# Will this change to a Trainium2 kernel pass its check?

The kernel runs 3 model parts in a row (electra, cnx2, lstm) on the 8 cores of one Trainium2 chip. It is written with Tile and Bass and kept as a source tree under src/, which a build step joins into one file. The check builds it, runs it in the instruction-level simulator with the race detector on, and compares the outputs with a reference. The source before the change passes.

## The change

~~~diff
--- a/src/lstm/config.py
+++ b/src/lstm/config.py
@@ -18,7 +18,7 @@
     "lstm_w_mdown": (None, SPLIT),
     "lstm_b_mdown": (SPLIT,),
 }
-CHUNKS = ((0, 4), (4, 4), (8, 3), (11, 1))
+CHUNKS = ((0, 4), (4, 4), (8, 2), (10, 2))
 BANKS = {"prepare": (5, 6), "gates": (0, 1), "proj": (2, 3), "flip": (4,), "up": (5,), "down": (6,)}
 def slot(kt):
     j, t = divmod(kt, 3)
--- a/src/lstm/tail.py
+++ b/src/lstm/tail.py
@@ -50,11 +50,7 @@
     yield
     for m in range(HT):
         up(env, i, m)
-        if n > 32:
-            env.exchange.gather(t("hall")[:, :, m, :], t("hid")[:, m, :], "R p n -> S p R n")
-            yield
-    if n == 32:
-        env.exchange.gather(t("hall")[:], t("hid")[:], "R p m n -> S p R m n")
+        env.exchange.gather(t("hall")[:, :, m, :], t("hid")[:, m, :], "R p n -> S p R n")
         yield
     ys = env.arena.turn(BANKS["down"], [n, OWN], name="ldown")
     bias_row(env, ys[:], n, env.tile("l_bdown")[:])
--- a/src/schedule.py
+++ b/src/schedule.py
@@ -46,7 +46,7 @@
     y1 = env.dram["y1"] = env.nc.dram_tensor("y1_rows", [384, 768], BF16)
     y2 = env.dram["y2"] = env.nc.dram_tensor("y2_rows", [384, 1536], BF16)
     names = ["l_xin", "l_trail", "l_rows", *(f"l_{t}_{i}" for i in range(len(CHUNKS)) for t in ("all_stats", "hin", "hall"))]
-    env.exchange.open(3 + STEPS + 1 + sum(4 if steps == 1 else 6 for _, steps in CHUNKS), [env.tile(n)[:] for n in names] + [env.dram["y0"][:, :], y1[:, :], y2[:, :]], stream="lstm")
+    env.exchange.open(3 + STEPS + 1 + 6 * len(CHUNKS), [env.tile(n)[:] for n in names] + [env.dram["y0"][:, :], y1[:, :], y2[:, :]], stream="lstm")
 def next_round(env):
     env.exchange.close()
     open_second_round(env)
~~~

## Review

The diff changes CHUNKS in src/lstm/config.py, the gathers in src/lstm/tail.py and the exchange count in src/schedule.py. This look reads src/lstm/tail.py around the hunk: which tiles do the gathers read and write, and what follows them in the tail?

~~~text
$ cat -n src/lstm/tail.py | sed -n '1,80p'
1	from src.common.env import ACT, ALU
2	from src.common.norms import inverse_root
3	from src.common.pipeline import accumulate
4	from src.common.transposes import flip
5	from src.common.vectors import column
6	from src.lstm.config import BANKS, CHUNKS, EPS, HT, KT, OWN, SEQ, slot
7	from src.lstm.plan import HID
8	def tiles(env, i):
9	    return lambda name: env.tile(f"l_{name}_{i}")
10	def bias_row(env, ps, n, bias):
11	    env.nc.tensor.matmul(ps, lhsT=env.tile("ones")[0:1, :n], rhs=bias, start=True, stop=False)
12	class Projection:
13	    def __init__(self, env):
14	        self.env, self.ps = env, None
15	    def step(self, i):
16	        env, nc = self.env, self.env.nc
17	        first, steps = next(c for c in CHUNKS if c[0] <= i < sum(c))
18	        if i == first:
19	            self.ps = env.arena.turn(BANKS["proj"], [steps * SEQ, OWN], name="proj")
20	        out = self.ps[(i - first) * SEQ : (i - first + 1) * SEQ, :]
21	        bias_row(env, out, SEQ, env.tile("l_bo")[:])
22	        for kt in range(KT):
23	            q, b = slot(kt)
24	            nc.tensor.matmul(out, lhsT=env.tile("l_trail")[:, i + 1, q, b, :], rhs=env.tile("l_wo")[:, kt, :], start=False, stop=kt == KT - 1)
25	def up(env, i, m):
26	    nc, t, n, w, cols = env.nc, tiles(env, i), CHUNKS[i][1] * SEQ, env.tile("l_up"), env.tile("l_hid_cols")
27	    ps = env.arena.turn(BANKS["up"], [128, n], name="lup")
28	    pairs = [(w[:, kt, m * 128 : (m + 1) * 128], t("hin")[:, kt, :]) for kt in range(KT)]
29	    relu = lambda: nc.scalar.activation(t("hid")[:, m, :], ps[:], ACT.Relu, bias=column(env, "l_hid", HID, "lstm_b_mup")[:, m : m + 1])
30	    with env.pipes["side"].section(f"up_{i}_{m}") as s:
31	        full = s.fill(ps, accumulate(ps[:], pairs), [w, t("hin")])
32	        s.run("scalar", relu, [t("hid"), cols], [full], empties=[ps])
33	def tail(env, i, ps):
34	    nc, t, (first, steps) = env.nc, tiles(env, i), CHUNKS[i]
35	    n, rows = steps * SEQ, slice(first * SEQ, (first + steps) * SEQ)
36	    nc.vector.tensor_tensor(t("z")[:], ps[:], t("res")[:], ALU.add)
37	    nc.vector.bn_stats(t("stats")[:], t("z")[:])
38	    env.exchange.gather(t("all_stats")[:], t("stats")[:], "R p c -> S p R c")
39	    yield
40	    small, zn, znT, out = t("small"), t("zn"), t("znT"), t("hin")
41	    nc.vector.bn_aggr(small[:, 0:2], t("all_stats")[:].rearrange("p r c -> p (r c)"))
42	    inverse_root(env, small[:, 2:3], small[:, 1:2], EPS)
43	    nc.vector.tensor_scalar(zn[:], t("z")[:], small[:, 0:1], small[:, 2:3], op0=ALU.subtract, op1=ALU.mult)
44	    nc.vector.tensor_tensor(zn[:], zn[:], env.tile("l_g")[:n, :], ALU.mult)
45	    nc.vector.tensor_tensor(t("znb")[:], zn[:], env.tile("l_b")[:n, :], ALU.add)
46	    flip(env, znT[:, 0:1, :], [t("znb")[:, 0:128]], BANKS["flip"], nc.vector.tensor_copy)
47	    flip(env, znT[0:64, 1:2, :], [t("znb")[:, 128:192]], BANKS["flip"], nc.vector.tensor_copy)
48	    pairs = [(out[:, 0:8, :], znT[:, 0, :]), (out[:, 8:12, :], znT[0:64, 1, :])]
49	    env.exchange.send(pairs, out[:], repeat="R (b u) n -> S (R u) b n", sizes={"u": 16})
50	    yield
51	    for m in range(HT):
52	        up(env, i, m)
53	        if n > 32:
54	            env.exchange.gather(t("hall")[:, :, m, :], t("hid")[:, m, :], "R p n -> S p R n")
55	            yield
56	    if n == 32:
57	        env.exchange.gather(t("hall")[:], t("hid")[:], "R p m n -> S p R m n")
58	        yield
59	    ys = env.arena.turn(BANKS["down"], [n, OWN], name="ldown")
60	    bias_row(env, ys[:], n, env.tile("l_bdown")[:])
61	    for m in range(HT):
62	        for r in range(8):
63	            nc.tensor.matmul(ys[:], lhsT=t("hall")[:, r, m, :], rhs=env.tile("l_down")[:, HT * r + m, :], start=False, stop=(m, r) == (HT - 1, 7))
64	        if m < HT - 1:
65	            yield
66	    nc.vector.tensor_tensor(t("y")[:], ys[:], t("z")[:], ALU.add)
67	    if i == len(CHUNKS) - 1:
68	        env.exchange.gather(env.tile("l_rows")[:], t("y")[:], "R p c -> S p R c")
69	        nc.sync.dma_start(out=env.outs[2][rows, :].rearrange("p (r c) -> p r c", r=8), in_=env.tile("l_rows")[:])
70	        return
71	    every = env.dram["y2"]
72	    env.exchange.gather(every[rows, :].rearrange("p (r c) -> p r c", r=8), t("y")[:], "R p c -> S p R c")
73	    yield
74	    nc.sync.dma_start(out=env.outs[2][rows, :], in_=every[rows, :])
~~~

The tail printed: line 54 gathers each column block m from hid into hall, lines 59-66 hold the ldown bank ys across yields, lines 67-70 pick the last chunk by index. The import at line 6 points to src/lstm/config.py. What are SEQ, HT, BANKS and CHUNKS there, in full?

~~~text
$ cat -n src/lstm/config.py | sed -n '1,40p'
1	D, GATES, SEQ, STEPS, OWN = 1536, 4, 32, 12, 192
2	GROUPS, WIDE, SLIM = 4, 48, 16
3	KT = 12
4	XK = 6
5	HIDDEN, MINE = 3072, 384
6	HT = MINE // 128
7	EPS = 1e-5
8	SPLIT = ("core_a", "core_b", "hbm")
9	SHARDS = {
10	    "lstm_h0": (None, SPLIT),
11	    "lstm_c0": (None, SPLIT),
12	    "lstm_w_o": (None, SPLIT),
13	    "lstm_b_o": (SPLIT,),
14	    "lstm_g_m": (SPLIT,),
15	    "lstm_b_m": (SPLIT,),
16	    "lstm_w_mup": (None, SPLIT),
17	    "lstm_b_mup": (SPLIT,),
18	    "lstm_w_mdown": (None, SPLIT),
19	    "lstm_b_mdown": (SPLIT,),
20	}
21	CHUNKS = ((0, 4), (4, 4), (8, 3), (11, 1))
22	BANKS = {"prepare": (5, 6), "gates": (0, 1), "proj": (2, 3), "flip": (4,), "up": (5,), "down": (6,)}
23	def slot(kt):
24	    j, t = divmod(kt, 3)
25	    return (2 * j + t, 0) if t < 2 else (2 * j, 1)
~~~

The tail printed: it is a generator whose yields split it into parts, and the diff changes chunk sizes that set those yields. This search follows the names CHUNKS, Projection and tail: which lines of src/ use them, and which file drives the generator?

~~~text
$ grep -rnE 'CHUNKS|Projection|\btail\(|STEPS|weave|interleave' src
src/electra/chain.py:4:from src.common.weave import run_all
src/cnx2/emit.py:4:from src.lstm.config import CHUNKS, OWN as UNITS, SEQ
src/cnx2/emit.py:19:    for i, (first, steps) in enumerate(CHUNKS):
src/schedule.py:13:from src.common.weave import Side
src/schedule.py:22:from src.lstm.config import CHUNKS, SHARDS as L_SHARDS, STEPS
src/schedule.py:48:    names = ["l_xin", "l_trail", "l_rows", *(f"l_{t}_{i}" for i in range(len(CHUNKS)) for t in ("all_stats", "hin", "hall"))]
src/schedule.py:49:    env.exchange.open(3 + STEPS + 1 + sum(4 if steps == 1 else 6 for _, steps in CHUNKS), [env.tile(n)[:] for n in names] + [env.dram["y0"][:, :], y1[:, :], y2[:, :]], stream="lstm")
src/lstm/chain.py:6:from src.lstm.config import CHUNKS, STEPS
src/lstm/chain.py:8:    side, projection = env.side, tail.Projection(env)
src/lstm/chain.py:18:    names = [f"tail {c}" for c in range(len(CHUNKS))]
src/lstm/chain.py:20:    for i in range(STEPS):
src/lstm/chain.py:23:        if i + 1 < STEPS:
src/lstm/chain.py:27:            for c, (first, steps) in enumerate(CHUNKS):
src/lstm/chain.py:29:                    side.add(names[c], tail.tail(env, c, projection.ps))
src/lstm/chain.py:35:    projection.step(STEPS - 1)
src/lstm/chain.py:36:    side.add(names[-1], tail.tail(env, len(CHUNKS) - 1, projection.ps))
src/lstm/config.py:1:D, GATES, SEQ, STEPS, OWN = 1536, 4, 32, 12, 192
src/lstm/config.py:21:CHUNKS = ((0, 4), (4, 4), (8, 3), (11, 1))
src/lstm/tail.py:6:from src.lstm.config import BANKS, CHUNKS, EPS, HT, KT, OWN, SEQ, slot
src/lstm/tail.py:12:class Projection:
src/lstm/tail.py:17:        first, steps = next(c for c in CHUNKS if c[0] <= i < sum(c))
src/lstm/tail.py:26:    nc, t, n, w, cols = env.nc, tiles(env, i), CHUNKS[i][1] * SEQ, env.tile("l_up"), env.tile("l_hid_cols")
src/lstm/tail.py:33:def tail(env, i, ps):
src/lstm/tail.py:34:    nc, t, (first, steps) = env.nc, tiles(env, i), CHUNKS[i]
src/lstm/tail.py:67:    if i == len(CHUNKS) - 1:
src/lstm/plan.py:3:from src.lstm.config import CHUNKS, GATES, HT, KT, MINE, OWN, SEQ, STEPS, WIDE, XK
src/lstm/plan.py:24:    "l_trail": ([128, STEPS + 1, 8, 2, SEQ], BF16, "c_fold_1", "l_tail"),
src/lstm/plan.py:28:for i, (_, steps) in enumerate(CHUNKS):
src/lstm/plan.py:44:PLAN[f"l_rows"] = ([CHUNKS[-1][1] * SEQ, 8, OWN], BF16, "c_fold_1", "l_tail")
~~~

HT is 384 // 128 = 3, SEQ is 32, and BANKS gives down the lone bank 6 and up bank 5, both also in prepare. The search pointed to src/lstm/chain.py lines 8 to 36, which add the tails to a side. Which step starts each tail, and what is run when a chunk's first or last step comes?

~~~text
$ cat -n src/lstm/chain.py | sed -n '1,45p'
1	from src.cnx2 import emit
2	from src.common.warm import warm
3	from src.electra import emit as e_emit
4	from src.electra.config import SECOND
5	from src.lstm import recur, tail
6	from src.lstm.config import CHUNKS, STEPS
7	def run(env):
8	    side, projection = env.side, tail.Projection(env)
9	    emit.hand_over(env)
10	    side.finish("electra b")
11	    env.stream.advance("l_xin")
12	    side.finish("lstm prepare")
13	    side.add("cnx2 emit", emit.emit(env))
14	    side.add("electra emit b", e_emit.emit(env, SECOND))
15	    side.add("unpack", emit.unpack(env))
16	    warm(env, 6)
17	    side.go("unpack")
18	    names = [f"tail {c}" for c in range(len(CHUNKS))]
19	    ps = recur.drive(env, 0)
20	    for i in range(STEPS):
21	        recur.step(env, i, ps)
22	        side.go("unpack", 1)
23	        if i + 1 < STEPS:
24	            ps = recur.drive(env, i + 1)
25	        if i > 0:
26	            projection.step(i - 1)
27	            for c, (first, steps) in enumerate(CHUNKS):
28	                if first + steps == i:
29	                    side.add(names[c], tail.tail(env, c, projection.ps))
30	        if i in (0, 1, 2, 3):
31	            side.go("cnx2 emit" if i < 2 else "electra emit b")
32	        warm(env, 1 if any(n in side.stages for n in names) else 6)
33	        side.share(names, 2)
34	    warm(env, 6)
35	    projection.step(STEPS - 1)
36	    side.add(names[-1], tail.tail(env, len(CHUNKS) - 1, projection.ps))
37	    side.race()
~~~

The search also showed src/schedule.py line 13 importing Side from src.common.weave, the class behind the side that runs the tails. How does Side order several added generators, and how many tails can be between two yields at one time?

~~~text
$ cat -n src/common/weave.py | sed -n '1,50p'
1	DONE = object()
2	def run_all(stage):
3	    for _ in stage:
4	        pass
5	class Side:
6	    def __init__(self):
7	        self.stages = {}
8	    def add(self, name, stage):
9	        assert name not in self.stages, name
10	        self.stages[name] = stage
11	    def go(self, name, quanta=1):
12	        for _ in range(quanta):
13	            if name not in self.stages:
14	                return
15	            if next(self.stages[name], DONE) is DONE:
16	                del self.stages[name]
17	    def finish(self, *names):
18	        for name in names:
19	            while name in self.stages:
20	                self.go(name)
21	    def share(self, names, quanta):
22	        for name in names:
23	            while quanta and name in self.stages:
24	                self.go(name)
25	                quanta -= 1
26	    def race(self):
27	        while self.stages:
28	            for name in reversed([*self.stages]):
29	                self.go(name)
~~~

The search pointed to src/lstm/plan.py lines 28 and 44, which size tiles from CHUNKS. Which offsets, regions and lifetimes do hall, hid, hin, rows and the other chunk tiles get, and do they change with chunks of two steps?

~~~text
$ cat -n src/lstm/plan.py | sed -n '1,60p'
1	from src.common.env import BF16, F32
2	from src.common.vectors import rows_plan
3	from src.lstm.config import CHUNKS, GATES, HT, KT, MINE, OWN, SEQ, STEPS, WIDE, XK
4	HID = [("lstm_b_mup", 1)]
5	PLAN = rows_plan("l_hid", HID, MINE, "c_load", "l_tail")
6	PLAN |= {
7	    "l_xin": ([128, 8, XK, 48], BF16, "c_fold_1", "l_recur"),
8	    "l_x": ([128, XK, 384], BF16, "c_fold_1", "l_recur"),
9	    "l_in": ([128, XK, GATES, OWN], BF16, "c_load", "l_recur"),
10	    "l_in2": ([128, XK, GATES, OWN], BF16, "c_load", "c_fold_1"),
11	    "l_back": ([128, KT, GATES, OWN], BF16, "c_load", "l_recur"),
12	    "l_bin": ([1, GATES, OWN], BF16, "c_load", "l_recur"),
13	    "l_wo": ([128, KT, OWN], BF16, "c_load", "l_tail"),
14	    "l_bo": ([1, OWN], BF16, "c_load", "l_tail"),
15	    "l_up": ([128, KT, MINE], BF16, "c_load", "l_tail"),
16	    "l_down": ([128, 8 * HT, OWN], BF16, "c_load", "l_tail"),
17	    "l_bdown": ([1, OWN], BF16, "c_load", "l_tail"),
18	    "l_g": ([128, OWN], BF16, "c_load", "l_tail"),
19	    "l_b": ([128, OWN], BF16, "c_load", "l_tail"),
20	    "l_c0": ([128, WIDE], BF16, "c_load", "c_fold_1"),
21	    "l_gc": ([128, 2, WIDE], F32, "c_load", "l_recur"),
22	    "l_h": ([128, 64], BF16, "c_load", "l_recur"),
23	    "l_hT": ([128, 2, 64], BF16, "c_load", "l_recur"),
24	    "l_trail": ([128, STEPS + 1, 8, 2, SEQ], BF16, "c_fold_1", "l_tail"),
25	    "l_act": ([128, 3, WIDE], F32, "l_recur", "l_recur"),
26	    "l_tmp": ([128, 3, WIDE], F32, "l_recur", "l_recur"),
27	}
28	for i, (_, steps) in enumerate(CHUNKS):
29	    n = steps * SEQ
30	    PLAN |= {
31	        f"l_res_{i}": ([n, OWN], BF16, "c_fold_1", "l_tail"),
32	        f"l_z_{i}": ([n, OWN], F32, "l_recur", "l_tail"),
33	        f"l_stats_{i}": ([n, 6], F32, "l_recur", "l_tail"),
34	        f"l_all_stats_{i}": ([n, 8, 6], F32, "c_fold_1", "l_tail"),
35	        f"l_small_{i}": ([n, 4], F32, "l_recur", "l_tail"),
36	        f"l_zn_{i}": ([n, OWN], F32, "l_recur", "l_tail"),
37	        f"l_znb_{i}": ([n, OWN], BF16, "l_recur", "l_tail"),
38	        f"l_znT_{i}": ([128, 2, n], BF16, "l_recur", "l_tail"),
39	        f"l_hin_{i}": ([128, KT, n], BF16, "c_fold_1", "l_tail"),
40	        f"l_hid_{i}": ([128, HT, n], BF16, "l_recur", "l_tail"),
41	        f"l_hall_{i}": ([128, 8, HT, n], BF16, "c_fold_1", "l_tail"),
42	        f"l_y_{i}": ([n, OWN], BF16, "l_recur", "l_tail"),
43	    }
44	PLAN[f"l_rows"] = ([CHUNKS[-1][1] * SEQ, 8, OWN], BF16, "c_fold_1", "l_tail")
45	STAGES = ["l_recur", "l_tail"]
~~~

Side.race takes one part per stage from newest to oldest (weave.py lines 26-29), share gives two parts a step to the oldest tail first, and plan.py lines 28-44 give each chunk its own tiles. By tail.py lines 36-66 tails 2 and 3 now both have nine or so parts, so their ldown tiles may overlap in bank 6. The arena.turn of line 59 leads on: what does it do to a bank's earlier tile when a new one is asked for?

~~~text
$ cat -n src/common/arena.py | sed -n '1,75p'
1	import concourse.bass as bass
2	from src.common.env import BF16, F32
3	SBUF_BYTES = 207 * 1024
4	BANK_BYTES = 2048
5	BANKS = 8
6	SIZE = {BF16: 2, F32: 4}
7	def width(shape, dtype):
8	    n = SIZE[dtype]
9	    for d in shape[1:]:
10	        n *= d
11	    return -(-n // 32) * 32
12	def lay_out(plan, order):
13	    at = {stage: i for i, stage in enumerate(order)}
14	    placed, offsets = [], {}
15	    for name, (shape, dtype, first, last) in sorted(plan.items(), key=lambda kv: (-width(*kv[1][:2]), kv[0])):
16	        a, b, w = at[first], at[last], width(shape, dtype)
17	        assert a <= b, name
18	        busy = sorted((lo, hi) for lo, hi, c, d in placed if not (d < a or b < c))
19	        spot = 0
20	        for lo, hi in busy:
21	            if spot + w <= lo:
22	                break
23	            spot = max(spot, hi)
24	        offsets[name] = spot
25	        placed.append((spot, spot + w, a, b))
26	        assert spot + w <= SBUF_BYTES, f"{name}: SBUF is full at {spot + w}"
27	    return offsets, max(hi for _, hi, _, _ in placed)
28	class Arena:
29	    def __init__(self, tc, stack, plan, order):
30	        self.plan, self.tiles, self.lasting = plan, {}, {}
31	        self.offsets, self.used = lay_out(plan, order)
32	        self.sbuf = stack.enter_context(tc.tile_pool(name="arena", bufs=1))
33	        self.psum = stack.enter_context(tc.tile_pool(name="banks", bufs=1, space=bass.MemoryType.PSUM))
34	        self.turns = {}
35	    def tile(self, name):
36	        if name not in self.tiles:
37	            shape, dtype, _, _ = self.plan[name]
38	            self.tiles[name] = self.sbuf.tile(list(shape), dtype, name=name, tag=name, offset=self.offsets[name])
39	        return self.tiles[name]
40	    def bank(self, at, shape, dtype=F32, name="bank"):
41	        assert at * BANK_BYTES + width(shape, dtype) <= BANKS * BANK_BYTES
42	        return self.psum.tile(list(shape), dtype, name=f"{name}_{at}", tag=f"{name}_{at}_{self.count()}", offset=at * BANK_BYTES)
43	    def fixed(self, key, at, shape, dtype=F32):
44	        if key not in self.lasting:
45	            self.lasting[key] = self.bank(at, shape, dtype, name=key)
46	        return self.lasting[key]
47	    def count(self):
48	        self.turns["n"] = self.turns.get("n", 0) + 1
49	        return self.turns["n"]
50	    def turn(self, banks, shape, dtype=F32, name="turn"):
51	        k = self.turns[banks] = self.turns.get(banks, -1) + 1
52	        return self.bank(banks[k % len(banks)], shape, dtype, name)
~~~

Arena.turn (arena.py lines 50-52) calls bank, which at lines 40-42 makes a tile with a fresh tag at the fixed offset bank times 2048, and nothing in those lines releases the old one. Two ldown tiles at offset 6 times 2048 may thus be open together. What does the Tile library do with overlapping offsets and with the release of the older tile?

~~~text
$ grep -rnE 'overlap|offset: .*None|slot.*release|def release|released|pending.*tile|deadlock' lib/concourse/tile.py
(library or docs, not printed)
~~~

In lib/concourse/tile.py the search pointed to line 93, on slot state and a scheduling deadlock, and to line 2735, on pools in tile_pool_trace.rs; neither states what an overlapping offset does to an open tile. The tile call in arena.py line 42 passes offset. Where in the docs is offset described for a pool's tile, with the rule for the tiles it overlaps?

~~~text
$ grep -rnE '(offset=|offset:|`offset`|overlapping).*|waits? (for|on) (the )?release|implicit(ly)? release|release_tile|auto.?release' docs
(library or docs, not printed)
~~~

In docs/trainium-docs/programming-models/02-tile.md the search pointed to lines 48-65, on tiles placed with an offset. What happens there to an older tile that is used again after a newer one has been written to the same bytes?

~~~text
$ cat -n docs/trainium-docs/programming-models/02-tile.md | sed -n '44,70p'
(library or docs, not printed)
~~~

Line 48 of that page says that a tile placed with an offset waits, at its first write, for the last use of the tiles written before it on its bytes; lines 44-70 do not say whether ready instructions may pass a blocked one. The name tc.manual_schedule stood in docs/SKILL.md line 167. Does src/ set the schedule order, and by which call?

~~~text
$ grep -rnE 'manual_schedule|TileContext|priority|tc\.schedule|scheduler|in_order|reuse_waits' src
src/schedule.py:61:    with tc.manual_schedule():
~~~

The search gave one line, src/schedule.py line 61, which opens tc.manual_schedule. Whether the tensor engine can pass tail 2's first ldown matmul while it waits turns on that call. What do the docs state about the instruction order under manual_schedule, and about a slot wait there?

~~~text
$ grep -rnE manual_schedule docs/trainium-docs/programming-models/02-tile.md
(library or docs, not printed)
~~~

Line 184 of 02-tile.md answers: under manual_schedule without an engine list every engine keeps the written order, and Tile still adds data waits. Part 6 of tails 3 and 2 both come in the sixth race round, so two ldown tiles are open in bank 6. Placement with the new sizes, the emit.py code and the extent of the schedule.py region were not read and stay open. Does the check stop there?

## Verdict

1. Change: CHUNKS ends (8, 2), (10, 2). Tail 3 loses the short path, whose lone yield followed the single gather, and tail 2 starts at step 10.
2. Count: per tail, stats, send, three hall gathers and y make 6; the new open reserves 6 per chunk. Closed by tail.py 38-72.
3. Projection: chunks alternate banks 2 and 3 (arena.py 50-52), and each tail gets its own ps as argument (chain.py 29, 36). No further proj turn on the same bank follows before the tails read them.
4. Tail 1 takes parts 1 at step 8, 2-3 at step 9, 4-5 at step 10, 6-7 at step 11 (share, quota 2). Tail 2 gets none before race.
5. Race runs newest first. Before, tail 3 opened ldown in round 4 and finished it in round 6, ahead of tail 2's part 6. Tail 1 closes its ldown in round 1.
6. Now tails 3 and 2 both reach part 6 in round 6. Tail 3 opens bank 6 and yields at line 65; tail 2 then opens bank 6. Its bias matmul must wait for tail 3's last use, the vector add of line 66 in round 8, which needs tail 3's later matmuls, written behind that bias matmul on the tensor engine.
7. Written order holds inside manual_schedule (schedule.py 61), which likely encloses this chain, so the waits form a cycle. This risk weighs most: deadlock.
8. Open: SBUF placement and emit.py, unread.

Forecast: deadlock.

## The check

~~~text
tile_stack_electra_cnx2_lstm.py: 37 modules, 1341 lines
E   concourse.bass_interp.DeadlockException: Deadlock detected!
E   Tile ldown_6_3871 (needed by I-3872, InstMatmult from src/lstm/tail.py:11) is waiting for a slot of tag 'ldown_6_145' of pool 'banks' (bufs=1); live tiles on the bytes of that tag's free slots: ldown_6_3861.
E   If tiles on the same bytes must be live at the same time, give one of them other bytes, for example with offset= or a larger ring window.
Core 0 deadlocked waiting for tile slot ldown_6_3871 (space=PSUM, bytes=262144, tag=Some("ldown_6_145_banks_98")) in I-3872
(cores stuck: [0]; every core's waits and its program are in check.log)
1 failed
~~~

## Finding the cause

The message confirms the cycle: tile ldown_6_3871 waits in tail.py line 11 for bank 6 while ldown_6_3861 is still live. One possible cure is a second bank for ldown that no open tile holds. Which banks do the other modules use, by arena.turn, fixed, bank or a BANKS table?

~~~text
$ grep -rnE 'BANKS|arena\.(turn|fixed|bank)\(|banks=|fixed\(' src
src/electra/project.py:15:    ps = env.arena.turn(PROJECT["qk"], [128, part.cols], name="qk")
src/electra/project.py:22:    ps = env.arena.bank(PROJECT["v"], [128, KEYS, 64], name="v")
src/electra/rows.py:15:    ps = env.arena.bank(part.banks["out"], [128, K, n], name="out")
src/electra/rows.py:31:    ps = env.arena.turn(part.banks["up"], [128, GROUP, n], name="up")
src/electra/rows.py:45:    ps, last = env.arena.bank(part.banks["down"], [128, K, n], name="down"), (KH - 1, K - 1)
src/electra/attend.py:7:        ps = env.arena.turn(part.banks["scores"], [128, 2, 512], name="scores")
src/electra/attend.py:14:    row = env.arena.bank(part.banks["row"], [1, part.tiles, 128], name="maxrow")
src/electra/attend.py:22:        ps = env.arena.turn(part.banks["keys"], [128, part.cols], name="keys")
src/electra/attend.py:31:        ps = env.arena.turn(part.banks["mix"], [n, 4, 65], name="mix")
src/cnx2/config.py:16:BANKS = {"prepare": (5, 6), "piece": (0, 1, 2), "sums": (3, 4), "up": (0, 1, 2), "total": 3, "down": (0, 1, 2, 3, 4)}
src/cnx2/mlp.py:1:from src.cnx2.config import BANKS, CT, HALO, HIDDEN, HT, OWN, PADDED, PIECES, POS, WIN
src/cnx2/mlp.py:15:    ps = [env.arena.turn(BANKS["up"], [128, 8, OWN], name="up") for _ in range(HT)]
src/cnx2/mlp.py:37:    ps = env.arena.bank(BANKS["total"], [128, 8 * HT], name="total")
src/cnx2/mlp.py:52:        banks = [env.arena.turn(BANKS["down"], [128, n], name="down") for _ in piece]
src/cnx2/conv.py:1:from src.cnx2.config import BANKS, EPS, OWN, PIECES, TAPS
src/cnx2/conv.py:5:    return ColumnNorm(env, f"c_n_{b}", BANKS["sums"], chan(env, f"g_a{b}"), EPS)
src/cnx2/conv.py:9:    u = env.arena.turn(BANKS["piece"], [128, len(piece), OWN], name="conv")
src/cnx2/fold.py:1:from src.cnx2.config import BANKS, CT, HALO, OWN, PIECES
src/cnx2/fold.py:8:    ps = env.arena.turn(BANKS["piece"], [128, len(piece), got.shape[3]], name="fold")
src/cnx2/load.py:1:from src.cnx2.config import BANKS, CHANNEL, CT, HALO, HID, POS, TAPS
src/cnx2/load.py:24:    vectors.turn(env, "c_chan", BANKS["prepare"])
src/cnx2/load.py:26:    vectors.turn(env, "c_hid", BANKS["prepare"])
src/cnx2/load.py:36:    vectors.add_through(env, hid(env, f"b_up{b}"), env.tile(f"c_up_{b}"), chan(env, f"b_a{b}", "bf"), BANKS["prepare"])
src/common/warm.py:6:    nc, ps = env.nc, env.arena.fixed("junk", JUNK_BANK, [128, 512], F32)
src/common/warm.py:10:    ps, ones = env.arena.fixed("junk", JUNK_BANK, [128, 512], F32), env.tile("ones")
src/common/warm.py:13:    nc, ps, tick = env.nc, env.arena.fixed("junk", JUNK_BANK, [128, 512], F32), env.tile("tick")
src/common/arena.py:5:BANKS = 8
src/common/arena.py:41:        assert at * BANK_BYTES + width(shape, dtype) <= BANKS * BANK_BYTES
src/common/arena.py:43:    def fixed(self, key, at, shape, dtype=F32):
src/common/transposes.py:5:    ps = env.arena.turn(banks, [width, len(blocks), n + n % 2], BF16, name="flip")
src/common/vectors.py:32:    ps = env.arena.turn(banks, [128, tiles], name="bias")
src/common/norms.py:38:                self.mean = self.env.arena.turn(self.banks, [128, n], name="mean")
src/common/norms.py:47:        v = env.arena.turn(self.banks, [n, 1], name="var")
src/common/norms.py:55:        self.rstd = env.arena.turn(self.banks, [128, n], name="rstd")
src/lstm/recur.py:2:from src.lstm.config import BANKS, GATES, GROUPS, KT, SEQ, WIDE, XK, slot
src/lstm/recur.py:13:    ps = env.arena.turn(BANKS["gates"], [128, GATES, WIDE], name="gates")
src/lstm/config.py:22:BANKS = {"prepare": (5, 6), "gates": (0, 1), "proj": (2, 3), "flip": (4,), "up": (5,), "down": (6,)}
src/lstm/tail.py:6:from src.lstm.config import BANKS, CHUNKS, EPS, HT, KT, OWN, SEQ, slot
src/lstm/tail.py:19:            self.ps = env.arena.turn(BANKS["proj"], [steps * SEQ, OWN], name="proj")
src/lstm/tail.py:27:    ps = env.arena.turn(BANKS["up"], [128, n], name="lup")
(45 lines in all)
~~~

The list cut at 40 of 45 lines shows lstm gates on banks 0 and 1, proj on 2 and 3, flip on 4, up on 5, and a fixed junk tile in warm.py whose bank number was not shown. Which bank is JUNK_BANK, and which banks do the electra tables hold?

~~~text
$ grep -rnE 'JUNK_BANK =|JUNK_BANK,? .*=|PROJECT =|banks=|"(scores|keys|mix|row|out|up|down|qk)": |BANKS\["(gates|flip|down|prepare)"\]' src
src/electra/config.py:28:PROJECT = {"flip": (0, 1, 2), "qk": (3, 4), "v": 5, "vectors": (5, 6)}
src/cnx2/config.py:16:BANKS = {"prepare": (5, 6), "piece": (0, 1, 2), "sums": (3, 4), "up": (0, 1, 2), "total": 3, "down": (0, 1, 2, 3, 4)}
src/cnx2/mlp.py:52:        banks = [env.arena.turn(BANKS["down"], [128, n], name="down") for _ in piece]
src/cnx2/load.py:24:    vectors.turn(env, "c_chan", BANKS["prepare"])
src/cnx2/load.py:26:    vectors.turn(env, "c_hid", BANKS["prepare"])
src/cnx2/load.py:36:    vectors.add_through(env, hid(env, f"b_up{b}"), env.tile(f"c_up_{b}"), chan(env, f"b_a{b}", "bf"), BANKS["prepare"])
src/common/warm.py:2:JUNK_BANK = 7
src/lstm/recur.py:13:    ps = env.arena.turn(BANKS["gates"], [128, GATES, WIDE], name="gates")
src/lstm/config.py:22:BANKS = {"prepare": (5, 6), "gates": (0, 1), "proj": (2, 3), "flip": (4,), "up": (5,), "down": (6,)}
src/lstm/tail.py:46:    flip(env, znT[:, 0:1, :], [t("znb")[:, 0:128]], BANKS["flip"], nc.vector.tensor_copy)
src/lstm/tail.py:47:    flip(env, znT[0:64, 1:2, :], [t("znb")[:, 128:192]], BANKS["flip"], nc.vector.tensor_copy)
src/lstm/tail.py:55:    ys = env.arena.turn(BANKS["down"], [n, OWN], name="ldown")
src/lstm/load.py:30:    return {"in": w_in, "small": small, "back": back, "out": out, "up": up, "down": down}
src/lstm/load.py:35:    vectors.turn(env, "l_hid", BANKS["prepare"])
~~~

A bank in the gates pair is a candidate only if recur writes and reads it no later than its last step. This read of src/lstm/recur.py, which the search named at line 13, asks when each gates tile is opened and last used.

~~~text
$ cat -n src/lstm/recur.py | sed -n '1,70p'
1	from src.common.env import ACT, ALU
2	from src.lstm.config import BANKS, GATES, GROUPS, KT, SEQ, WIDE, XK, slot
3	def share_first(env):
4	    env.nc.vector.transpose(env.tile("l_hT")[:, 0, :], env.tile("l_h")[:])
5	    send(env, 0)
6	def send(env, i):
7	    out = env.tile("l_trail")[:, i].rearrange("p q b s -> p q (b s)")
8	    env.exchange.gather(out, env.tile("l_hT")[:, i % 2, :], "R (q u) c -> S (R u) q c", sizes={"u": 16})
9	def spots(ps):
10	    return [(ps[SEQ * j : SEQ * (j + 1)], slice(WIDE * j, WIDE * (j + 1))) for j in range(GROUPS)]
11	def drive(env, i):
12	    nc, x, w_in, b_in = env.nc, env.tile("l_x"), env.tile("l_in"), env.tile("l_bin")
13	    ps = env.arena.turn(BANKS["gates"], [128, GATES, WIDE], name="gates")
14	    for out, cols in spots(ps):
15	        nc.tensor.matmul(out, lhsT=env.tile("ones")[0:1, :SEQ], rhs=b_in[:, :, cols], start=True, stop=False)
16	    for k in range(XK):
17	        for out, cols in spots(ps):
18	            nc.tensor.matmul(out, lhsT=x[:, k, i * SEQ : (i + 1) * SEQ], rhs=w_in[:, k, :, cols], start=False, stop=False)
19	    return ps
20	def step(env, i, ps):
21	    nc, trail, back = env.nc, env.tile("l_trail"), env.tile("l_back")
22	    for kt in range(KT):
23	        q, b = slot(kt)
24	        for out, cols in spots(ps):
25	            nc.tensor.matmul(out, lhsT=trail[:, i, q, b, :], rhs=back[:, kt, :, cols], start=False, stop=kt == KT - 1)
26	    act, gc, tmp, h, hT = (env.tile(f"l_{n}") for n in ("act", "gc", "tmp", "h", "hT"))
27	    nc.scalar.activation(act[:, 0:2], ps[:, 0:2], ACT.Sigmoid)
28	    nc.scalar.activation(gc[:, 0], ps[:, 2], ACT.Tanh)
29	    nc.scalar.activation(act[:, 2], ps[:, 3], ACT.Sigmoid)
30	    nc.vector.tensor_tensor(tmp[:, 0:2], act[:, 0:2], gc[:], ALU.mult)
31	    nc.vector.tensor_tensor(gc[:, 1], tmp[:, 0], tmp[:, 1], ALU.add)
32	    nc.scalar.activation(tmp[:, 2], gc[:, 1], ACT.Tanh)
33	    nc.vector.tensor_tensor(h[:, :WIDE], act[:, 2], tmp[:, 2], ALU.mult)
34	    nc.vector.transpose(hT[:, (i + 1) % 2, :], h[:])
35	    send(env, i + 1)
~~~

Chain.py adds the cnx2 and electra emits and unpack to the same side, and src/cnx2/emit.py line 19 loops over CHUNKS. Does emit there use a PSUM bank while the tails run, and does it depend on the chunk sizes?

~~~text
$ cat -n src/cnx2/emit.py | sed -n '1,60p'
1	import concourse.bass as bass
2	from src.cnx2.config import CT, OWN
3	from src.common.transposes import flip
4	from src.lstm.config import CHUNKS, OWN as UNITS, SEQ
5	def hand_over(env):
6	    env.exchange.gather(env.tile("l_xin")[:], env.tile("c_y")[:], "R p k c -> S p R k c")
7	def unpack(env):
8	    x = env.tile("l_x")[:].rearrange("p k (r c) -> p k r c", c=OWN)
9	    for r in range(8):
10	        env.nc.vector.tensor_copy(x[:, :, r, :], env.tile("l_xin")[:, r, :, :])
11	        yield
12	def emit(env):
13	    nc, y, rows, every = env.nc, env.tile("c_y"), env.tile("c_rows"), env.dram["y1"]
14	    flip(env, rows[:].rearrange("p (k c) -> p k c", c=128), [y[:, k, :] for k in range(CT)], (5, 6), nc.scalar.copy)
15	    env.exchange.gather(every[:, :], rows[:], "R p c -> S (R p) c")
16	    yield
17	    nc.sync.dma_start(out=env.outs[1][:, :], in_=every[:, :])
18	    cols = bass.ds(env.ranks["sync"] % 4 * UNITS, UNITS)
19	    for i, (first, steps) in enumerate(CHUNKS):
20	        nc.sync.dma_start(out=env.tile(f"l_res_{i}")[:], in_=every[first * SEQ : (first + steps) * SEQ, cols])
21	    yield
~~~

The lines read answer that JUNK_BANK is 7; drive opens a gates tile in bank 0 or 1 and the step of the same number uses it, in the next pass of the loop except for step 0 (recur.py 13-29, chain.py 19-24), with no drive past STEPS; emit.py's one flip, in its first part, takes a bank of the pair (5, 6). Electra's emit was not read and stays open. Does the check pass with ldown turning between banks 6 and 0?

The message names ldown_6_3871, wanted by the bias matmul of tail.py line 11 while ldown_6_3861 is live on bank 6. With CHUNKS ending (8, 2), (10, 2), tail 3 now takes the three-gather path, so its ldown opens in its sixth part instead of its fourth. Tail 2, which starts at step 10 but gets no part before the race because tail 1 uses the quota, also opens its ldown in its sixth part. In race round 6, tail 3 opens bank 6 and yields; tail 2 then asks for the same bank. Under manual_schedule the tensor engine keeps the written order, so tail 2's matmul stands ahead of the tail 3 matmuls that would lead to the release. The CHUNKS line sets it off: no chunk has n == 32 any more, so the removed branch would not have run.

~~~diff
--- a/src/lstm/config.py
+++ b/src/lstm/config.py
@@ -19,7 +19,7 @@
     "lstm_b_mdown": (SPLIT,),
 }
 CHUNKS = ((0, 4), (4, 4), (8, 2), (10, 2))
-BANKS = {"prepare": (5, 6), "gates": (0, 1), "proj": (2, 3), "flip": (4,), "up": (5,), "down": (6,)}
+BANKS = {"prepare": (5, 6), "gates": (0, 1), "proj": (2, 3), "flip": (4,), "up": (5,), "down": (6, 0)}
 def slot(kt):
     j, t = divmod(kt, 3)
     return (2 * j + t, 0) if t < 2 else (2 * j, 1)
~~~

The check likely passes. Tails 0, 1, 3 and 2 open ldown in that order, on banks 6, 0, 6 and 0. Tail 1 opens bank 0 at step 11, after the last gates use there at step 10, and tails 3 and 2 no longer share a bank.

~~~text
tile_stack_electra_cnx2_lstm.py: 37 modules, 1341 lines
Relative error of output 0 in the simulator: 2.749e-03
Relative error of output 1 in the simulator: 4.247e-03
Relative error of output 2 in the simulator: 5.148e-03
1 passed
~~~

## Why

After the change tail 3, like tail 2, takes three hall gathers (src/lstm/tail.py) and opens ldown in its sixth part; Side.race reaches both in round six. Tail 3 opens its tile on bank 6 and yields with two of its three matmul groups unwritten. Tail 2's bias matmul then waits for the last use of that tile, the vector add behind those groups. Inside a manual_schedule region without engines=, every engine issues in written order (02-tile.md), so the waits closed a cycle: ldown_6_3871 waited while ldown_6_3861 was live. Changing only "down" to (6, 0) passed, which bears out the shared bank; no run varied the order alone. In these runs, two ldown tiles open at once across yields on one bank failed; finishing one before opening the next, or separate banks, held.

Read before the verdict: src/lstm/tail.py:1-80, src/lstm/config.py:1-40, src/lstm/chain.py:1-45, src/common/weave.py:1-50, src/lstm/plan.py:1-60, src/common/arena.py:1-75, docs/trainium-docs/programming-models/02-tile.md:44-70.
